# Will this change to a Trainium2 kernel pass its check?

The kernel runs 4 model parts in a row (aimv2, gmlpb, mamba370, rnnt) on the 8 cores of one Trainium2 chip. It is written with Tile and Bass and kept as a source tree under src/, which a build step joins into one file. The check builds it, runs it in the instruction-level simulator with the race detector on, and compares the outputs with a reference. The source before the change passes.

## The change

~~~diff
--- a/src/aimv2/dense.py
+++ b/src/aimv2/dense.py
@@ -1,4 +1,4 @@
-from src.aimv2.down import down_first
+from src.aimv2.down import first_out, first_sums
 from src.aimv2.gate_up import gate_up
 from src.aimv2.project import norm, project
 from src.common.dims import ACT, GELU, LN_EXP, SILU
@@ -35,7 +35,8 @@
         nc.scalar.preload_act_table_set(LN_EXP)
         copied[0].hold(nc.tensor, copied[1])
         k.dve.hold(nc.tensor, ready)
-        *_, ready = down_first(k, 0, k.bank[4])
+        first_sums(k, 0, k.bank[4])
+        ready = first_out(k, 0, k.bank[4])
         turn.tiles([k.bank[b] for b in (5, 7, 3, 6)])
         warm(k, k.bank[0], 4)
         ready = dense_in.norm_in(k, ready, [k.bank[4]])
--- a/src/aimv2/down.py
+++ b/src/aimv2/down.py
@@ -1,33 +1,29 @@
 from src.common.dims import ABC, ALU, D
 from src.common.section import finished
-def down_first(k, n, bank, between=1):
-    nc, pe, dve = k.nc, k.pe, k.dve
-    for f in range(22):
+TILES = 22
+def first_sums(k, n, bank, lo=0, hi=TILES, last_use=False):
+    nc = k.nc
+    for f in range(lo, hi):
         k.stream.ready(nc.tensor, f"down{n}{f // 8}")
-        last = nc.tensor.matmul(bank[0:ABC, :], k["hid"][:, f, 0:ABC], k[f"down{n}{f // 8}"][:, f % 8, :], start=f == 0, stop=f == 21)
-        if f == 21:
-            c = pe(last)
-            for j in range(3):
-                k.stream.release(f"down{n}{j}", pe, c, last=False)
-            pe.hold(nc.vector, c)
-            cols = slice(512 * n, 512 * n + 512)
-            c = dve(nc.vector.tensor_tensor(k["y0_0"][:, cols], bank[0:ABC, :], k["x1_0"][:, cols], ALU.add))
-            finished(k, "y0_0", (dve, c))
-        if f % between == between - 1:
-            yield c if f == 21 else None
-def down_rest(k, bank):
-    nc, pe, dve = k.nc, k.pe, k.dve
-    for f in range(22):
+        last = nc.tensor.matmul(bank[0:ABC, :], k["hid"][:, f, 0:ABC], k[f"down{n}{f // 8}"][:, f % 8, :], start=f == 0, stop=f == TILES - 1)
+    return k.pe(last)
+def first_out(k, n, bank):
+    k.pe.hold(k.nc.vector)
+    cols = slice(512 * n, 512 * n + 512)
+    c = k.dve(k.nc.vector.tensor_tensor(k["y0_0"][:, cols], bank[0:ABC, :], k["x1_0"][:, cols], ALU.add))
+    finished(k, "y0_0", (k.dve, c))
+    return c
+def rest_sums(k, bank):
+    nc = k.nc
+    for f in range(TILES):
         for n in range(2):
             k.stream.ready(nc.tensor, f"down{n}{f // 8}")
-            last = nc.tensor.matmul(bank[D * n:D * n + D, :], k["hid"][:, f, ABC:ABC + D], k[f"down{n}{f // 8}"][:, f % 8, :], start=f == 0, stop=f == 21)
-        if f == 21:
-            c = pe(last)
-            for n in range(2):
-                for j in range(3):
-                    k.stream.release(f"down{n}{j}", pe, c)
-            pe.hold(nc.vector, c)
-            finished(k, "y0_1", (dve, dve(nc.vector.tensor_tensor(k["y0_1"][:], bank[:], k["x1_1"][:], ALU.add))))
-        if f % 2:
-            yield
+            last = nc.tensor.matmul(bank[D * n:D * n + D, :], k["hid"][:, f, ABC:ABC + D], k[f"down{n}{f // 8}"][:, f % 8, :], start=f == 0, stop=f == TILES - 1)
+    c = k.pe(last)
+    for n in range(2):
+        for j in range(3):
+            k.stream.release(f"down{n}{j}", k.pe, c)
+def rest_out(k, bank):
+    k.pe.hold(k.nc.vector)
+    finished(k, "y0_1", (k.dve, k.dve(k.nc.vector.tensor_tensor(k["y0_1"][:], bank[:], k["x1_1"][:], ALU.add))))
 
--- a/src/gmlpb/dense_out.py
+++ b/src/gmlpb/dense_out.py
@@ -1,4 +1,4 @@
-from src.aimv2.down import down_first
+from src.aimv2.down import first_sums
 from src.common.dims import ABC, ALU
 from src.common.feed import warm
 from src.common.section import finished, section
@@ -28,6 +28,5 @@
         warm(k, k.bank[4], 8)
         finished(k, "send4", (dve, norm_in(k, c, k.bank[6])))
         tap_diagonals(k)
-        for _ in down_first(k, 1, k.bank[4], 22):
-            pass
+        first_sums(k, 1, k.bank[7], 10)
 
--- a/src/gmlpb/spatial.py
+++ b/src/gmlpb/spatial.py
@@ -1,5 +1,5 @@
+from src.aimv2.down import first_sums
 from src.common.dims import ABC
-from src.common.feed import warm
 from src.common.section import behind, finished, section
 from src.gmlpb.config import TILE
 def spatial(k):
@@ -26,5 +26,5 @@
         for b in range(4):
             finished(k, f"bank{b}", (pe, pe.n), copied[b])
         behind(k)
-        warm(k, k.bank[4], 10)
+        first_sums(k, 1, k.bank[7], 0, 10)
 
--- a/src/mamba370/mix.py
+++ b/src/mamba370/mix.py
@@ -8,6 +8,7 @@
         k, nc = self.k, self.k.nc
         bank = self.banks[h % 2]
         k.act.hold(nc.tensor, self.exp[h - 2][1] if h > 1 else self.rows)
+        k.dve.hold(nc.tensor, self.columns)
         c = k.pe(nc.tensor.matmul(bank[:], k["heads"][:, h:h + 1].to_broadcast([12, 128]), k["run3"][:], start=True, stop=True))
         self.scaled[h] = (bank, c)
     def fade(self, h):
--- a/src/mamba370/project.py
+++ b/src/mamba370/project.py
@@ -5,7 +5,7 @@
     nc, recv, hT = k.nc, k["recv4"], k["mhT"]
     k.pool(nc.gpsimd.memset(k["pre"][:, :, 0:4], 0.0))
     ready = []
-    for t, (engine, lane) in enumerate(((nc.vector, k.dve), (nc.scalar, k.act), (nc.vector, k.dve), (nc.gpsimd, k.pool))):
+    for t, (engine, lane) in enumerate(((nc.vector, k.dve), (nc.scalar, k.act), (nc.vector, k.dve), (nc.scalar, k.act))):
         copy = engine.copy if engine is nc.scalar else engine.tensor_copy
         ready.append((lane, lane(copy(hT[:, t, 0:480].rearrange("p (i c j) -> p i c j", i=STEPS, c=CORES), recv[:, :, t, 0:A].rearrange("p c (i j) -> p i c j", i=STEPS)))))
     ready.append((k.dve, k.dve(nc.vector.tensor_copy(hT[:, :, 480:512].rearrange("p k (c j) -> p k c j", c=CORES), recv[:, :, :, A:AB].rearrange("p c k j -> p k c j")))))
--- a/src/mamba370/sequence.py
+++ b/src/mamba370/sequence.py
@@ -1,10 +1,11 @@
-from src.aimv2.down import down_rest
-from src.common.feed import Feed, warm
+from src.aimv2.down import first_out, rest_sums
+from src.common.feed import warm
 from src.common.section import behind, finished, section
 from src.mamba370 import link
 from src.mamba370.mix import Mix
 from src.mamba370.project import Project, in_order
 from src.mamba370.steps import running_sum, softplus, step_sizes
+from src.rnnt.loads import biases
 EXP = "exp_and_others"
 def sequence(k):
     nc = k.nc
@@ -12,15 +13,19 @@
         p = Project(k, k.bank[1:3], k.bank[3:5])
         for lane, c in in_order(k):
             lane.hold(nc.tensor, c)
-        ready = step_sizes(k, k.bank[7])
+        ready = step_sizes(k, k.bank[6])
         k.pe.hold(nc.sync)
-        k.stream.issue("mwo10")
+        k.stream.issue("rback0")
         nc.scalar.preload_act_table_set(EXP)
         p.tile(2, nc.vector, k.dve)
         ready = softplus(k, ready)
+        k.dve.hold(nc.sync, first_out(k, 1, k.bank[7]))
+        rows = biases(k, k.io[0])
+        k.stream.issue("mwo10")
         p.tile(3, nc.scalar, k.act)
         p.tile(0, nc.vector, k.dve)
-        mix = Mix(k, k.bank[5:7], running_sum(k, ready, k.bank[7], k.bank[0]))
+        mix = Mix(k, [k.bank[5], k.bank[6]], running_sum(k, ready, k.bank[6], k.bank[0]))
+        k.pool.hold(nc.tensor)
         p.conv(2)
         p.tile(1, nc.scalar, k.act)
         mix.spread(0)
@@ -54,7 +59,8 @@
         mix.join(3)
         mix.product(3, vd)
         end = mix.finish(1, nc.vector, k.dve)
+        finished(k, ["rrow", "bo", "bmd"], (k.io[0], rows))
         finished(k, "send5", (k.dve, end), (k.pool, first))
         behind(k)
-        Feed(down_rest(k, k.bank[0])).drain()
+        rest_sums(k, k.bank[0])
 
--- a/src/rnnt/last.py
+++ b/src/rnnt/last.py
@@ -1,29 +1,27 @@
+from src.aimv2.down import rest_out
 from src.common.dims import LN_EXP, SIGMOID
 from src.common.feed import Feed, warm
 from src.common.section import behind, finished, section
 from src.mamba370 import own
 from src.rnnt.drive import drive
-from src.rnnt.loads import biases
 from src.rnnt.loop import loop
 from src.rnnt.mlp import mlp, residual, statistics
 def last(k):
     nc = k.nc
     with section(k, "last"):
-        rows = biases(k, k.io[2])
         padded = k.pool(nc.gpsimd.memset(k["trC"][:], 0.0))
         nc.scalar.preload_act_table_set(LN_EXP)
         gained, squared = own.gains_out(k)
+        rest_out(k, k.bank[0])
         k.dve.hold(nc.sync, gained[0])
         k.stream.issue("mwo11")
-        first = Feed(own.w_out(k, 0, gained, lambda: k.act.hold(nc.vector, scale), k.bank[0]))
+        first = Feed(own.w_out(k, 0, gained, lambda: k.act.hold(nc.vector, scale), k.bank[2]))
         first.take(4)
         scale = own.sums(k, squared, k.bank[1])
         nc.scalar.preload_act_table_set(SIGMOID)
         first.drain()
         ready = k.dve.n
-        k.io[2].hold(nc.tensor, rows)
         ready = drive(k, ready)
-        k.io[2].hold(nc.vector, rows)
         k.pool.hold(nc.vector, padded)
         k.stream.issue("rup0")
         k.stream.issue("rdn0")
--- a/src/rnnt/plan.py
+++ b/src/rnnt/plan.py
@@ -2,7 +2,7 @@
 from src.common.dims import A, BF16, F32, STEPS
 from src.rnnt.config import DIM, GATES
 PLAN = {
-    "rrow": (W + 16896, [1, GATES], BF16),
+    "rrow": (W, [1, GATES], BF16),
     "rxT": (W + 41760, [128, 4, A], BF16),
     "drive": (W + 42272, [A, 3, DIM], BF16),
     "trT": (W + 45344, [128, STEPS + 1, 128], BF16),
@@ -11,8 +11,8 @@
     "hb": (W + 49184, [128, 128], BF16),
     **{n: (W + 49440 + 512 * i, [128, 128], F32) for i, n in enumerate(("rg", "zg", "ng", "rn", "rn2", "zh", "omz", "nt"))},
     "trC": (W + 53536, [128, 4, 64], BF16),
-    "bo": (W + 19968, [128, 128], BF16),
-    "bmd": (W + 20224, [128, 128], BF16),
+    "bo": (W + 3072, [128, 128], BF16),
+    "bmd": (W + 3328, [128, 128], BF16),
     "x3": (W + 54048, [128, 2, 128], F32),
     "rhn": (W + 55072, [128, 2, 128], BF16),
     "rhT": (W + 55584, [128, 4, 64], BF16),
~~~

## Review

The diff moves rrow to W, bo to W + 3072 and bmd to W + 3328, issues rback0 on sync before mwo10, and loads biases in sequence. This look asks where rback0, mwo10, rrow, bo, bmd and the stream are defined and used in src.

~~~text
$ grep -rnE 'rback|mwo1|"rrow"|"bo"|"bmd"|stream\b.*=|biases|def (issue|ready|release|hold|finished|behind|section)\b' src
src/main.py:25:    k.stream = Stream(k, schedule.LOADS, schedule.SLOT)
src/aimv2/down.py:11:                k.stream.release(f"down{n}{j}", pe, c, last=False)
src/aimv2/dense.py:27:        def behind(g):
src/common/section.py:3:def section(k, name):
src/common/section.py:18:def finished(k, names, *at):
src/common/section.py:21:def behind(k):
src/common/stream.py:25:    def issue(self, upto):
src/common/stream.py:34:    def ready(self, engine, *names):
src/common/stream.py:38:    def release(self, name, lane, count, last=True):
src/common/lanes.py:12:    def hold(self, engine, count=None):
src/mamba370/sequence.py:17:        k.stream.issue("mwo10")
src/mamba370/weights.py:18:    k.stream.release(name, dve, dve(last), last=part > 0)
src/rnnt/drive.py:14:        c = pe(nc.tensor.matmul(ps[0:A, :], k["ones"][0:1, 0:A], k["rrow"][:, 512 * gate:512 * gate + 512], start=False, stop=True))
src/rnnt/last.py:6:from src.rnnt.loads import biases
src/rnnt/last.py:12:        rows = biases(k, k.io[2])
src/rnnt/last.py:17:        k.stream.issue("mwo11")
src/rnnt/loop.py:30:    k.stream.ready(nc.tensor, "rback0", "rback1")
src/rnnt/loop.py:39:                    w = k[f"rback{kt // 2}"][:, kt % 2, gate, 128 * g:128 * g + 128]
src/rnnt/loop.py:68:        k.stream.release(f"rback{h}", pe, pe.n)
src/rnnt/mlp.py:22:    dve(nc.vector.tensor_tensor(x3[:, h, :], k.bank[BANK[h]][:, 0:128], k["bo"][:], ALU.add))
src/rnnt/mlp.py:84:    dve(nc.vector.tensor_tensor(k["x3"][:], k["x3"][:], k["bmd"][:].unsqueeze(1).to_broadcast([128, 2, 128]), ALU.add))
src/rnnt/plan.py:5:    "rrow": (W + 16896, [1, GATES], BF16),
src/rnnt/plan.py:14:    "bo": (W + 19968, [128, 128], BF16),
src/rnnt/plan.py:15:    "bmd": (W + 20224, [128, 128], BF16),
src/rnnt/loads.py:14:GATES += [(f"rback{h}", [128, 2, 3, 512], _gates("rnnt_w_back", h, [(0, 2, 1), (1, 0, 2)])) for h in range(2)]
src/rnnt/loads.py:18:def biases(k, lane):
src/rnnt/loads.py:20:    lane.dma(start(out=k["rrow"][:], in_=k.ins["rnnt_b_in"].unsqueeze(0)))
src/rnnt/loads.py:21:    for t, name in (("bo", "rnnt_b_o"), ("bmd", "rnnt_b_mdown")):
~~~

The grep put the stream in src/common/stream.py with issue at line 25, ready at 34 and release at 38, fed by schedule.LOADS and schedule.SLOT at src/main.py:25. The diff drops last=False releases and moves an issue to rback0, so this look asks how issue, ready and release treat slots and missing releases.

~~~text
$ cat -n src/common/stream.py | sed -n '1,60p'
1	from src.common.arena import RING, SLOT, SLOTS
2	from src.common.lanes import Lane
3	from src.common.section import finished
4	class Stream:
5	    def __init__(self, k, loads, slots):
6	        self.k, self.loads, self.next = k, loads, 0
7	        self.lane = [Lane(k.tc, f"slot{s}") for s in range(SLOTS)]
8	        self.slot = {load[0]: s for load, s in zip(loads, slots, strict=True)}
9	        self.holder, self.freed = {}, set()
10	        self.credit, self.arrival = {}, {}
11	        k.lanes += self.lane
12	        k.loose |= set(self.lane)
13	    def restart(self):
14	        self.credit, self.arrival = {}, {}
15	    def take(self, engine):
16	        name, shape, _ = self.loads[self.next]
17	        s = self.slot[name]
18	        old = self.holder.get(s)
19	        assert old is None or old in self.freed, f"{name} would overwrite {old}, which is still in use"
20	        for lane, count in self.credit.pop(s, ()):
21	            lane.hold(engine, count)
22	        self.holder[s] = name
23	        self.next += 1
24	        return self.k.place(name, RING + SLOT * s, shape)
25	    def issue(self, upto):
26	        k = self.k
27	        while upto not in self.holder.values() or self.holder[self.slot[upto]] != upto:
28	            name, _, parts = self.loads[self.next]
29	            t, lane = self.take(k.nc.sync), self.lane[self.slot[name]]
30	            for where, src in parts(k):
31	                lane.dma(k.nc.sync.dma_start(out=t[where], in_=src))
32	            self.arrival[name] = lane.n
33	            finished(k, name, (lane, lane.n))
34	    def ready(self, engine, *names):
35	        for name in names:
36	            if name in self.arrival:
37	                self.lane[self.slot[name]].hold(engine, self.arrival[name])
38	    def release(self, name, lane, count, last=True):
39	        s = self.slot[name]
40	        arrived = [(self.lane[s], self.arrival[name])] if name in self.arrival else []
41	        finished(self.k, name, *arrived, (lane, count))
42	        if last:
43	            self.credit[s] = ((lane, count),)
44	            self.freed.add(name)
~~~

The grep put the load list and slots in schedule.LOADS and schedule.SLOT, named at src/main.py:25. Given that the changed sequence issues rback0 before mwo10 on sync, this look asks in what order the loads stand and which slots rback0, mwo10 and the down tiles occupy.

~~~text
$ cat -n src/schedule.py | sed -n '1,70p'
1	from src.aimv2 import loads as aimv2_loads
2	from src.aimv2.attention import attention
3	from src.aimv2.dense import dense
4	from src.common import exchange, outputs, vectors
5	from src.common.dims import AB, ABC
6	from src.common.section import section
7	from src.gmlpb import loads as gmlpb_loads
8	from src.gmlpb.dense_out import dense_out
9	from src.gmlpb.spatial import spatial
10	from src.mamba370 import loads as mamba_loads
11	from src.mamba370.sequence import sequence
12	from src.rnnt.last import last
13	from src.rnnt import loads as rnnt_loads
14	LOADS = [*gmlpb_loads.POSITION, *aimv2_loads.FIRST, *mamba_loads.W_IN, *aimv2_loads.DOWN[0], *gmlpb_loads.W_IN, *gmlpb_loads.W_OUT,
15	         *aimv2_loads.DOWN[1], *mamba_loads.W_OUT[0], *rnnt_loads.GATES, *mamba_loads.W_OUT[1], *rnnt_loads.DENSE]
16	SLOT = [*range(14), 1,
17	        0, 2, 3,
18	        4, 5, 6,
19	        7, 8, 9, 10, 11,
20	        12, 13, 1,
21	        0, 2,
22	        7, 8, 9, 10,
23	        11, 3,
24	        7, 8, 0, 2, 11]
25	def run(k):
26	    outs = k.outs
27	    attention(k)
28	    turn = "R e S t -> S e R t"
29	    exchange.send(k, (k["recv1a"][:], k["send1a"][:], turn), (k["recv1b"][:], k["send1b"][:], turn))
30	    with section(k, "vectors"):
31	        vectors.turn(k, k.bank[4:6])
32	    dense(k)
33	    exchange.send(k, (k["recv2"][:], k["gvn"][:].rearrange("p (s f) -> p s f", s=8), "R t S f -> S t R f"))
34	    spatial(k)
35	    exchange.send(k, (k["recv3"][:], k["send3"][:], "R f S q t -> S f R q t"))
36	    dense_out(k)
37	    exchange.send(k, (k["recv4"][:], k["send4"][:], "R p q l -> S p R q l"))
38	    sequence(k)
39	    exchange.send(k, (k["recv5"][:], k["send5"][:], "R p S f l -> S p R f l"))
40	    y1, first, rest = outputs.gather(k, ("y1_all", k["y1"][:]), ("y0_first", k["y0_0"][:]), ("y0_rest", k["y0_1"][:]))
41	    last(k)
42	    outputs.store(k, outs[1], y1, ABC)
43	    y2, = outputs.gather(k, ("y2_all", k["y2"][:]))
44	    outputs.store(k, outs[0], first, ABC)
45	    outputs.store_last(k, outs[0], rest)
46	    outputs.store(k, outs[2], y2, AB)
47	    outputs.store_halves(k, outs[3], outputs.gather_halves(k, k["y3"]))
~~~

Lines 37 to 47 of src/schedule.py place the gather of y0_0 and y0_1 at line 40, before last at line 41, while the diff moves the y0_1 write (rest_out) into last. Slots come from lines 16 to 24, and take asserts release. What do section, finished and behind order between units?

~~~text
$ cat -n src/common/section.py | sed -n '1,60p'
1	from contextlib import contextmanager
2	@contextmanager
3	def section(k, name):
4	    for lane in k.lanes:
5	        lane.restart()
6	    k.stream.restart()
7	    k.used, k.early, done = {}, {}, {}
8	    with k.tc.tile_critical(name=name, done=done):
9	        yield
10	        ends = [(lane, lane.n) for lane in k.lanes if lane.n and lane not in k.loose]
11	        for tensor_name, tensor in k.used.items():
12	            for lane, count in k.early.get(tensor_name, ends):
13	                done.setdefault((lane.sem, count), []).append(tensor[:])
14	        for lane in k.lanes:
15	            if lane.n:
16	                done.setdefault((lane.sem, lane.n), [])
17	    k.used = None
18	def finished(k, names, *at):
19	    for n in [names] if isinstance(names, str) else names:
20	        k.early[n] = at
21	def behind(k):
22	    t = k["scrap"]
23	    k.dve(k.nc.vector.memset(t[0:1, 0:1], 0.0))
24	    k.act(k.nc.scalar.copy(t[32:33, 0:1], k["eps"][32:33, :]))
25	    if k.pool.n:
26	        k.pool.hold(k.nc.gpsimd)
27	        k.pool(k.nc.gpsimd.memset(t[64:65, 0:1], 0.0))
~~~

Line 40 of src/schedule.py calls outputs.gather with y0_1 before line 41 calls last, where the changed source now runs rest_out, the write of y0_1. This look asks which engine and waits gather uses and whether it reads y0_1 at once.

~~~text
$ cat -n src/common/outputs.py | sed -n '1,70p'
1	from src.common import exchange
2	from src.common.dims import A, AB, ABC, BF16, CORES, D, SEQ
3	def on_first(k):
4	    return k.tc.If(k.core == 0)
5	def gather(k, *sources):
6	    out = [k.nc.dram_tensor(name, [CORES, *t.shape], BF16) for name, t in sources]
7	    exchange.send(k, *[(g[:], t, "R p f -> S R p f") for g, (_, t) in zip(out, sources)])
8	    return out
9	def store(k, out, g, rows):
10	    start = k.nc.sync.dma_start
11	    with on_first(k):
12	        start(out=out[0:480, :].rearrange("(i c j) f -> c i (j f)", c=CORES, j=SEQ), in_=g[:, 0:A, :].rearrange("c (i j) f -> c i (j f)", j=SEQ))
13	        start(out=out[480:512, :].rearrange("(c r) f -> c r f", c=8), in_=g[:, A:AB, :])
14	        if rows == ABC:
15	            start(out=out[512:768, :].rearrange("(c r) f -> c r f", c=8), in_=g[:, AB:ABC, :])
16	def gather_halves(k, y3):
17	    out = [k.nc.dram_tensor(f"y3_{h}", [CORES, 32, 512], BF16) for h in range(2)]
18	    exchange.send(k, *[(g[:], y3[:, h, :], "R (j t) f -> S R t (j f);j=4") for h, g in enumerate(out)])
19	    return out
20	def store_halves(k, out, halves):
21	    with on_first(k):
22	        for h, g in enumerate(halves):
23	            rows = out[240 * h:240 * h + 240, :].rearrange("(i c j) f -> c i (j f)", c=CORES, j=SEQ)
24	            k.nc.sync.dma_start(out=rows, in_=g[:, 0:30, :].rearrange("c (i j) f -> c i (j f)", j=SEQ))
25	def store_last(k, out, g):
26	    with on_first(k):
27	        for n in range(2):
28	            k.nc.sync.dma_start(out=out[768:1280, 512 * n:512 * n + 512].rearrange("(c r) f -> c r f", c=8), in_=g[:, D * n:D * n + D, :])
~~~

The gather lines showed that gather passes the y0_1 tile straight to exchange.send, without a deferred write. The section lines showed no mechanism ordering a later section before an earlier read. This look asks how src/main.py resolves a tile name to memory and what k[name] and k.place do on first use.

~~~text
$ cat -n src/main.py | sed -n '1,60p'
1	from src import schedule
2	from src.aimv2.plan import PLAN as AIMV2
3	from src.common.consts import PLAN as CONSTS
4	from src.common.kit import Kit
5	from src.common.stream import Stream
6	from src.common.vectors import PLAN as VECTORS
7	from src.gmlpb.plan import PLAN as GMLPB
8	from src.mamba370.plan import PLAN as MAMBA
9	from src.rnnt.plan import PLAN as RNNT
10	EIGHT = ("core_a", "core_b", "hbm")
11	def input_shard_spec():
12	    return {
13	        "aimv2_w_q": (None, EIGHT),
14	        "aimv2_w_k": (None, EIGHT),
15	        "aimv2_w_v": (None, EIGHT),
16	        "mamba370_w_z": (None, EIGHT),
17	        "mamba370_w_dt": (None, EIGHT),
18	        "mamba370_dt_bias": (EIGHT,),
19	        "mamba370_a_log": (EIGHT,),
20	        "mamba370_skip": (EIGHT,),
21	        "rnnt_h0": (EIGHT, None),
22	    }
23	def tile_stack_aimv2_gmlpb_mamba370_rnnt_kernel(tc, ins, outs):
24	    k = Kit(tc, ins, outs, [CONSTS, VECTORS, AIMV2, GMLPB, MAMBA, RNNT])
25	    k.stream = Stream(k, schedule.LOADS, schedule.SLOT)
26	    schedule.run(k)
~~~

Gather hands y0_1 directly to exchange.send before last runs. This look asks where y0_1, x1_1, hid, scrap and W are placed, where y0_0 and y0_1 are used, and where send and place are defined.

~~~text
$ grep -rnE 'y0_1|y0_0|x1_1|"hid"|"scrap"|^W =|^RING|^[A-Z_0-9]+ = .*(W|RING)|def (send|place|__getitem__|hold|dma|biases|bank|tiles)|"(send5|recv5|recv4|send4|heads|run3|mhT|pre)"' src
src/aimv2/down.py:7:        last = nc.tensor.matmul(bank[0:ABC, :], k["hid"][:, f, 0:ABC], k[f"down{n}{f // 8}"][:, f % 8, :], start=f == 0, stop=f == 21)
src/aimv2/down.py:14:            c = dve(nc.vector.tensor_tensor(k["y0_0"][:, cols], bank[0:ABC, :], k["x1_0"][:, cols], ALU.add))
src/aimv2/down.py:15:            finished(k, "y0_0", (dve, c))
src/aimv2/down.py:23:            last = nc.tensor.matmul(bank[D * n:D * n + D, :], k["hid"][:, f, ABC:ABC + D], k[f"down{n}{f // 8}"][:, f % 8, :], start=f == 0, stop=f == 21)
src/aimv2/down.py:30:            finished(k, "y0_1", (dve, dve(nc.vector.tensor_tensor(k["y0_1"][:], bank[:], k["x1_1"][:], ALU.add))))
src/aimv2/project.py:7:    x0, x1 = k["x1_0"], k["x1_1"]
src/aimv2/project.py:25:    x0, x1, h0, h1 = k["x1_0"], k["x1_1"], k["h2_0"], k["h2_1"]
src/aimv2/plan.py:31:    "x1_1": (W + 4096, [128, 512], F32),
src/aimv2/plan.py:35:    "y0_0": (W + 12352, [ABC, DIM], BF16),
src/aimv2/plan.py:36:    "y0_1": (W + 14400, [128, 512], BF16),
src/aimv2/plan.py:38:    "hid": (W + 32768, [128, 22, OWN], BF16),
src/aimv2/attend.py:49:    def place(self, b):
src/aimv2/gate_up.py:11:    h2T, hid = k["h2T"], k["hid"]
src/schedule.py:14:LOADS = [*gmlpb_loads.POSITION, *aimv2_loads.FIRST, *mamba_loads.W_IN, *aimv2_loads.DOWN[0], *gmlpb_loads.W_IN, *gmlpb_loads.W_OUT,
src/schedule.py:37:    exchange.send(k, (k["recv4"][:], k["send4"][:], "R p q l -> S p R q l"))
src/schedule.py:39:    exchange.send(k, (k["recv5"][:], k["send5"][:], "R p S f l -> S p R f l"))
src/schedule.py:40:    y1, first, rest = outputs.gather(k, ("y1_all", k["y1"][:]), ("y0_first", k["y0_0"][:]), ("y0_rest", k["y0_1"][:]))
src/common/section.py:22:    t = k["scrap"]
src/common/kit.py:7:    def __getitem__(self, b):
src/common/kit.py:26:    def place(self, name, offset, shape, dtype=BF16):
src/common/kit.py:31:    def __getitem__(self, name):
src/common/arena.py:8:RING = 86 * KB
src/common/arena.py:11:EXTRA = RING + SLOT * SLOTS
src/common/arena.py:18:    def place(self, name, offset, shape, dtype=BF16):
src/common/lanes.py:10:    def dma(self, inst):
src/common/lanes.py:12:    def hold(self, engine, count=None):
src/common/consts.py:12:    "scrap": (CONST + 5184, [128, 1], F32),
src/common/consts.py:15:    "heads": (CONST + 6048, [12, 4], BF16),
src/common/consts.py:37:    t, g = k["heads"][:], k.nc.gpsimd
src/common/exchange.py:1:def send(k, *moves):
src/gmlpb/dense_in.py:15:    x, st, xn = k["y0_0"], k["gstats"], k["gxn"]
src/gmlpb/plan.py:5:WPP = [W + 12352, W + 13888, W + 16640, W + 18176, *(EXTRA + 1536 * i for i in range(4))]
src/gmlpb/dense_out.py:26:        c = dve(nc.vector.tensor_tensor(y[:], k.bank[5][0:ABC, :], k["y0_0"][:, 0:512], ALU.add))
src/gmlpb/dense_out.py:29:        finished(k, "send4", (dve, norm_in(k, c, k.bank[6])))
src/gmlpb/position.py:16:    def tiles(self, banks):
src/mamba370/mix.py:11:        c = k.pe(nc.tensor.matmul(bank[:], k["heads"][:, h:h + 1].to_broadcast([12, 128]), k["run3"][:], start=True, stop=True))
src/mamba370/mix.py:48:        k, nc, mix, send, zs = self.k, self.k.nc, self.k["mix"], self.k["send5"], self.k["zs"]
src/mamba370/project.py:5:    nc, recv, hT = k.nc, k["recv4"], k["mhT"]
src/mamba370/project.py:6:    k.pool(nc.gpsimd.memset(k["pre"][:, :, 0:4], 0.0))
src/mamba370/project.py:20:            last = k.nc.tensor.matmul(bank[0:m, :], k["wf"][:, kt, lo:lo + m], k["mhT"][:, kt, :], start=kt == 0, stop=kt == 3)
(56 lines in all)
~~~

The greps showed y0_1 at W + 14400 in src/aimv2/plan.py and WPP bytes at W + 13888 in src/gmlpb/plan.py, and pointed to src/common/kit.py lines 26 to 31. This look asks what k[name] does when a name is first read: does it allocate, and does it free the overlapping tile?

~~~text
$ cat -n src/common/kit.py | sed -n '1,60p'
1	from src.common.arena import Arena
2	from src.common.dims import BF16
3	from src.common.lanes import Lane
4	class Banks:
5	    def __init__(self, k):
6	        self.k = k
7	    def __getitem__(self, b):
8	        if isinstance(b, slice):
9	            return [self[i] for i in range(8)[b]]
10	        if self.k.used is not None:
11	            self.k.used[f"bank{b}"] = self.k.arena.bank[b]
12	        return self.k.arena.bank[b]
13	class Kit:
14	    def __init__(self, tc, ins, outs, plans):
15	        self.tc, self.nc = tc, tc.nc
16	        self.ins, self.outs = {n: t[:] for n, t in ins.items()}, [o[:] for o in outs]
17	        self.arena = Arena(tc.nc)
18	        self.bank = Banks(self)
19	        self.plan = {n: p for plan in plans for n, p in plan.items()}
20	        self.kept, self.used = {}, None
21	        self.core = tc.nc.sync.partition_id()
22	        self.pe, self.act, self.dve, self.pool = self.engine_lanes = [Lane(tc, n) for n in ("pe", "act", "dve", "pool")]
23	        self.io = [Lane(tc, f"io{i}") for i in range(16)]
24	        self.lanes = [*self.engine_lanes, *self.io]
25	        self.loose = set(self.io)
26	    def place(self, name, offset, shape, dtype=BF16):
27	        t = self.kept[name] = self.arena.place(name, offset, shape, dtype)
28	        if self.used is not None:
29	            self.used[name] = t
30	        return t
31	    def __getitem__(self, name):
32	        if name not in self.kept:
33	            return self.place(name, *self.plan[name])
34	        if self.used is not None:
35	            self.used[name] = self.kept[name]
36	        return self.kept[name]
~~~

The grep pointed to send at src/common/exchange.py line 1, which receives y0_1 from gather at src/schedule.py line 40. This look asks which instruction reads the source tile and whether send itself waits on anything.

~~~text
$ cat -n src/common/exchange.py | sed -n '1,30p'
1	def send(k, *moves):
2	    with k.tc.collective(replica_groups=[list(range(8))], shared_outs=[m[0] for m in moves], sems=len(moves)) as cc:
3	        for sem, (out, src, pattern) in zip(cc.sems, moves):
4	            pattern, *sizes = pattern.split(";")
5	            how = "rearrange" if "S" in pattern.split("->")[0] else "repeat"
6	            sizes = {name: int(n) for name, n in (s.split("=") for s in sizes)}
7	            count = cc.remote_dma_broadcast_einops(out, src, remote_sem=sem, sizes=sizes or None, **{how: pattern})
8	            cc.wait_inc(sem, count, acquire=[out])
~~~

The kit lines showed that k[name] places a tile at its first naming, and the exchange lines that send broadcasts the source at line 7, with a wait_inc for the arrivals in out after it at line 8 and no wait written before it. The first naming of y0_1 would then be line 40 of src/schedule.py. Do the libraries refuse, or report at run time, a read of a tile without a writer?

~~~text
$ grep -rnE '[Uu]ninit|[Uu]nwritten|read before|never written|without (a )?writ|no writer|not (been )?written|before it (is|was) written|poison' lib/concourse
(library or docs, not printed)
~~~

Line 27 of src/common/kit.py hands placement to Arena.place, which the earlier grep listed at src/common/arena.py line 18. This look asks whether placing y0_1 at W + 14400 frees the overlapping earlier tile, and whether a tile can be placed twice or released early.

~~~text
$ cat -n src/common/arena.py | sed -n '1,50p'
1	from concourse import mybir
2	from src.common.dims import BF16, F32
3	KB = 1024
4	TOTAL = 206 * KB
5	CONST = 0
6	RECV = 6 * KB
7	WORK = 22 * KB
8	RING = 86 * KB
9	SLOT = 8 * KB
10	SLOTS = 14
11	EXTRA = RING + SLOT * SLOTS
12	class Arena:
13	    def __init__(self, nc):
14	        self.nc = nc
15	        self.slab = nc.alloc_sbuf_tensor("arena", [128, TOTAL], mybir.dt.uint8)
16	        self.base = 16512
17	        self.bank = [nc.alloc_psum_tensor(f"bank{b}", [128, 512], F32) for b in range(8)]
18	    def place(self, name, offset, shape, dtype=BF16):
19	        return self.nc.alloc_sbuf_tensor_at(name, list(shape), dtype, offset=self.base + offset)
~~~

Arena lines 18 to 19 place a named tensor at a fixed offset with no freeing, and the library grep showed a poison fill and a check_uninitialized_reads flag, which do not settle stale bytes. Does the simulator track which tensor last wrote a byte, so that a read of y0_1 over another tensor's bytes is reported?

~~~text
$ grep -rnE 'stale|check_uninit|alias(ed|ing)? (read|tensor|bytes)|another tensor|other tensor|last writ(er|ten)|overwritten by|different tensor|clobber' lib/concourse/bass_interp.py
(library or docs, not printed)
~~~

The last grep matched line 1122 of bass_interp.py, about ending a pass early, so owner tracking by the simulator stays unproven. On the lines read, y0_1 is gathered at src/schedule.py line 40 and written afterwards, within last at line 41. Does the check report that as a bad read?

## Verdict

1. The change splits down_rest: rest_sums stays in sequence, while rest_out, which writes y0_1, moves into last.

2. Before, down.py line 30 wrote y0_1 within sequence, at src/schedule.py line 38. Gather at line 40 followed and broadcast it to y0_rest.

3. Now line 40 still runs before last at line 41. outputs.py lines 5 to 8 pass the tile to exchange.send, whose lines 2 to 8 broadcast at that point; nothing there defers the read. Kit lines 31 to 33 place y0_1 at this first naming, W + 14400, and arena lines 18 to 19 give an address without data. finished (section.py lines 18 to 20) acts on the section in progress and cannot reorder an earlier gather. This hazard fires: the read has no preceding write of y0_1.

4. WPP[1] starts at W + 13888. Stale bytes of another tensor likely lie under y0_1. The library lines read did not show how this is reported; wrong values is the likely alternative.

5. Stream: take lines 17 to 21 refuse an unreleased holder. Issuing rback0 then mwo10 keeps list order. Slots 12, 13 and 1 of down1 do not recur later in SLOT, and the dropped release carried last=False, with which lines 42 to 44 free nothing.

6. Still open: other users of bank 7 between spatial and sequence, tiles sharing W to W + 3584 with rrow, bo and bmd, the io0 wait, and the Mix and projection engine changes. They weigh less than step 3.

Forecast: bad read.

## The check

~~~text
tile_stack_aimv2_gmlpb_mamba370_rnnt.py: 51 modules, 1927 lines
E   concourse.bass_interp.WorkerFailure: Worker process crashed during simulation: 1 (exit code 1), 2 (exit code 1), 3 (exit code 1), 5 (exit code 1), 6 (exit code 1)
E   Worker 1 raised RuntimeError: Attempt to read data for sbuf tensor timed_kernel/y0_1_2745 (id: 181) accessed memory that's potentially conflicting with
E     - timed_kernel/hT_224 (debug: Some(OpDebugInfo(OpDebugInfoData { op_name: None, tensorizer_id: None, filename: Some("tile_stack_aimv2_gmlpb_mamba370_rnnt.py"), lineno: Some(46), bass_funcname: Some("common_arena__Arena.place"), kernel_name: Some("test_tile_stack_aimv2_gmlpb_mamba370_rnnt:timed_kernel"), 
E     - timed_kernel/wpp1_785 (debug: Some(OpDebugInfo(OpDebugInfoData { op_name: None, tensorizer_id: None, filename: Some("tile_stack_aimv2_gmlpb_mamba370_rnnt.py"), lineno: Some(46), bass_funcname: Some("common_arena__Arena.place"), kernel_name: Some("test_tile_stack_aimv2_gmlpb_mamba370_rnnt:timed_kernel"), 
E    [len(self.mem_ids) = 212]
E   caused by RuntimeError: in instruction I-2752: OpDebugInfo(OpDebugInfoData { op_name: None, tensorizer_id: None, filename: Some("tile_stack_aimv2_gmlpb_mamba370_rnnt.py"), lineno: Some(1809), bass_funcname: Some("common_exchange__send"), kernel_name: Some("test_tile_stack_aimv2_gmlpb_mamba370_rnnt:timed_kernel"), 
E   (The other workers' errors are in this exception's `raised`, and on stderr.)
1 failed
~~~

## Finding the cause

The result answered that the check reports it as a bad read: y0_1 read while its bytes belong to hT and wpp1, in exchange send. Moving the y0_rest gather past last keeps rest_out in last, if y0_1 survives there. Which src/rnnt/plan.py tiles cover W + 14400 or x1_1 at W + 4096?

~~~text
$ cat -n src/rnnt/plan.py | sed -n '1,50p'
1	from src.common.arena import WORK as W
2	from src.common.dims import A, BF16, F32, STEPS
3	from src.rnnt.config import DIM, GATES
4	PLAN = {
5	    "rrow": (W, [1, GATES], BF16),
6	    "rxT": (W + 41760, [128, 4, A], BF16),
7	    "drive": (W + 42272, [A, 3, DIM], BF16),
8	    "trT": (W + 45344, [128, STEPS + 1, 128], BF16),
9	    "state0": (W + 48160, [128, 128], F32),
10	    "state1": (W + 48672, [128, 128], F32),
11	    "hb": (W + 49184, [128, 128], BF16),
12	    **{n: (W + 49440 + 512 * i, [128, 128], F32) for i, n in enumerate(("rg", "zg", "ng", "rn", "rn2", "zh", "omz", "nt"))},
13	    "trC": (W + 53536, [128, 4, 64], BF16),
14	    "bo": (W + 3072, [128, 128], BF16),
15	    "bmd": (W + 3328, [128, 128], BF16),
16	    "x3": (W + 54048, [128, 2, 128], F32),
17	    "rhn": (W + 55072, [128, 2, 128], BF16),
18	    "rhT": (W + 55584, [128, 4, 64], BF16),
19	    "rtmp": (W + 56096, [128, 4, 64], F32),
20	    "rhid": (W + 57120, [128, 16, 64], BF16),
21	    "y3": (W + 59168, [128, 2, 128], BF16),
22	    "rstats": (W + 59680, [128, 24], F32),
23	}
~~~

The diff shows src/rnnt/last.py as the file that now calls rest_out and no longer loads the biases. This look asks where rest_out stands against the first writes in bank 0 and where y2 and y3 are written, so that a later gather follows y0_1.

~~~text
$ cat -n src/rnnt/last.py | sed -n '1,60p'
1	from src.aimv2.down import rest_out
2	from src.common.dims import LN_EXP, SIGMOID
3	from src.common.feed import Feed, warm
4	from src.common.section import behind, finished, section
5	from src.mamba370 import own
6	from src.rnnt.drive import drive
7	from src.rnnt.loop import loop
8	from src.rnnt.mlp import mlp, residual, statistics
9	def last(k):
10	    nc = k.nc
11	    with section(k, "last"):
12	        padded = k.pool(nc.gpsimd.memset(k["trC"][:], 0.0))
13	        nc.scalar.preload_act_table_set(LN_EXP)
14	        gained, squared = own.gains_out(k)
15	        rest_out(k, k.bank[0])
16	        k.dve.hold(nc.sync, gained[0])
17	        k.stream.issue("mwo11")
18	        first = Feed(own.w_out(k, 0, gained, lambda: k.act.hold(nc.vector, scale), k.bank[2]))
19	        first.take(4)
20	        scale = own.sums(k, squared, k.bank[1])
21	        nc.scalar.preload_act_table_set(SIGMOID)
22	        first.drain()
23	        ready = k.dve.n
24	        ready = drive(k, ready)
25	        k.pool.hold(nc.vector, padded)
26	        k.stream.issue("rup0")
27	        k.stream.issue("rdn0")
28	        half = []
29	        rest = Feed(own.w_out(k, 1, gained, lambda: None, k.bank[1]))
30	        def between(i):
31	            if rest.take(2) < 2:
32	                k.stream.issue("rdn1")
33	                warm(k, k.bank[3], 4)
34	            if i == 6:
35	                half.append(residual(k, 0, k.dve.n))
36	        def after(i):
37	            if i == 7:
38	                statistics(k, 0, half[0])
39	        end = loop(k, ready, between, after)
40	        nc.scalar.preload_act_table_set(LN_EXP)
41	        end = mlp(k, end)
42	        finished(k, "y3", (k.dve, end))
43	        behind(k)
~~~

The first grep of send5 and pre showed mamba tiles without their offsets. This look asks which mamba tiles of src/mamba370/plan.py, the plan imported at src/main.py line 8, lie over x1_1 at W + 4096, y0_1 at W + 14400 or the rrow bytes from W on.

~~~text
$ cat -n src/mamba370/plan.py | sed -n '1,60p'
1	from src.common.arena import EXTRA, RECV
2	from src.common.arena import WORK as W
3	from src.common.dims import AB, BF16, CORES, F32
4	from src.mamba370.config import DIM, T
5	PLAN = {
6	    "dtap": (W + 41728, [128, 16, 128], BF16),
7	    "hn": (W + 16896, [AB, 512], BF16),
8	    "mjunk": (W + 17920, [AB, 512], BF16),
9	    "send4": (W + 18944, [128, 4, AB], BF16),
10	    "mstats": (W + 64896, [128, 8], F32),
11	    "recv4": (RECV + 8704, [128, CORES, 4, AB], BF16),
12	    "mhT": (W + 20448, [128, 4, T], BF16),
13	    "pre": (W + 24544, [128, 4, 516], BF16),
14	    "u": (W + 28672, [128, 4, T], BF16),
15	    "zs": (W + 9728, [128, 2, T], BF16),
16	    **{n: (EXTRA + 64 * i, [128, 4, 4], F32) for i, n in enumerate(("xb", "ab", "da", "runp"))},
17	    "parts": (EXTRA + 256, [128, 4, 12], BF16),
18	    "run3": (W + 47872, [12, T], BF16),
19	    "th0": (W + 49920, [128, T], BF16),
20	    "th1": (W + 50944, [128, T], BF16),
21	    "runc": (W + 51968, [128, 4, 4], F32),
22	    "dtc": (W + 52032, [128, 4, 4], F32),
23	    "vd": (W + 52096, [128, 4, 4, 64], BF16),
24	    "gtd": (W + 54144, [128, 4, 128], BF16),
25	    "gto": (W + 55168, [128, 768], BF16),
26	    "fdd0": (W + 56704, [128, 4, 128], BF16),
27	    "fdo0": (W + 57728, [128, 768], BF16),
28	    "fdo1": (W + 16896, [128, 768], BF16),
29	    "fdd1": (W + 18432, [128, 4, 128], BF16),
30	    "dg": (W + 59264, [128, 4, 128], F32),
31	    **{f"ltd{i}": (W + 61312 + 1024 * i, [128, 4, 128], BF16) for i in range(2)},
32	    **{f"lto{i}": (W + (63360 if i == 0 else 8192), [128, 768], BF16) for i in range(2)},
33	    "mix": (W + 6144, [128, T], F32),
34	    "send5": (EXTRA + 6144, [128, CORES, 2, AB], BF16),
35	    "recv5": (RECV + 12800, [128, CORES, 2, AB], BF16),
36	    "mg": (W + 24576, [128, 16, AB], BF16),
37	    "sq": (W + 26624, [128, 16, AB], BF16),
38	    "y2": (W + 22528, [AB, DIM], BF16),
39	}
~~~

The failing instruction lies in send, called by gather at line 40 of src/schedule.py before last. This look asks how lines 25 to 47 now read in the changed tree, so that the patch can copy whole lines.

~~~text
$ cat -n src/schedule.py | sed -n '25,47p'
25	def run(k):
26	    outs = k.outs
27	    attention(k)
28	    turn = "R e S t -> S e R t"
29	    exchange.send(k, (k["recv1a"][:], k["send1a"][:], turn), (k["recv1b"][:], k["send1b"][:], turn))
30	    with section(k, "vectors"):
31	        vectors.turn(k, k.bank[4:6])
32	    dense(k)
33	    exchange.send(k, (k["recv2"][:], k["gvn"][:].rearrange("p (s f) -> p s f", s=8), "R t S f -> S t R f"))
34	    spatial(k)
35	    exchange.send(k, (k["recv3"][:], k["send3"][:], "R f S q t -> S f R q t"))
36	    dense_out(k)
37	    exchange.send(k, (k["recv4"][:], k["send4"][:], "R p q l -> S p R q l"))
38	    sequence(k)
39	    exchange.send(k, (k["recv5"][:], k["send5"][:], "R p S f l -> S p R f l"))
40	    y1, first, rest = outputs.gather(k, ("y1_all", k["y1"][:]), ("y0_first", k["y0_0"][:]), ("y0_rest", k["y0_1"][:]))
41	    last(k)
42	    outputs.store(k, outs[1], y1, ABC)
43	    y2, = outputs.gather(k, ("y2_all", k["y2"][:]))
44	    outputs.store(k, outs[0], first, ABC)
45	    outputs.store_last(k, outs[0], rest)
46	    outputs.store(k, outs[2], y2, AB)
47	    outputs.store_halves(k, outs[3], outputs.gather_halves(k, k["y3"]))
~~~

In src/rnnt/plan.py and src/mamba370/plan.py no listed tile starts at W + 14400; bmd starts at W + 3328 in 256 bytes and mix at W + 6144, either side of x1_1. Lines 40, 41 and 43 give the order of the two outputs.gather calls and last; line 47 gathers y3 too. Does the kernel pass with y0_rest gathered beside y2_all?

The message names sbuf tensor y0_1, read in common_exchange__send while its bytes conflict with hT and wpp1. In src/schedule.py line 40 gathers y1, y0_0 and y0_1 into y1_all, y0_first and y0_rest before last runs at line 41. The change deletes the y0_1 addition from the end of down_rest, which ran in sequence at line 38, and calls rest_out(k, k.bank[0]) at line 15 of src/rnnt/last.py instead. Nothing has written y0_1 when line 40 broadcasts it: kit line 33 merely places it at W + 14400, where wpp1 and hT wrote earlier. Moving that addition behind line 40 sets it off, since src/schedule.py was left as it was. The patch gathers y0_1 after last, together with y2.

~~~diff
--- a/src/schedule.py
+++ b/src/schedule.py
@@ -37,10 +37,10 @@
     exchange.send(k, (k["recv4"][:], k["send4"][:], "R p q l -> S p R q l"))
     sequence(k)
     exchange.send(k, (k["recv5"][:], k["send5"][:], "R p S f l -> S p R f l"))
-    y1, first, rest = outputs.gather(k, ("y1_all", k["y1"][:]), ("y0_first", k["y0_0"][:]), ("y0_rest", k["y0_1"][:]))
+    y1, first = outputs.gather(k, ("y1_all", k["y1"][:]), ("y0_first", k["y0_0"][:]))
     last(k)
     outputs.store(k, outs[1], y1, ABC)
-    y2, = outputs.gather(k, ("y2_all", k["y2"][:]))
+    y2, rest = outputs.gather(k, ("y2_all", k["y2"][:]), ("y0_rest", k["y0_1"][:]))
     outputs.store(k, outs[0], first, ABC)
     outputs.store_last(k, outs[0], rest)
     outputs.store(k, outs[2], y2, AB)
~~~

The conflict on y0_1 should disappear, because rest_out precedes its gather, and the kernel likely passes. The remaining risk is a further fault behind it, such as bank 7 being shared between spatial and sequence, which these lines did not rule out.

~~~text
tile_stack_aimv2_gmlpb_mamba370_rnnt.py: 51 modules, 1927 lines
Relative error of output 0 in the simulator: 3.386e-03
Relative error of output 1 in the simulator: 5.303e-03
Relative error of output 2 in the simulator: 7.127e-03
Relative error of output 3 in the simulator: 8.396e-03
1 passed
~~~

The fix was run again with one part left out at a time (lines of the changed kernel):
- src/schedule.py:40: needed; without it: E   ValueError: Tensor name 'y0_rest' already used (TensorDebugInfo(tensor_name='y0_rest', format='NHC', shape=VecI64([8, 128, 512])))
- src/schedule.py:43: needed; without it: E   NameError: name 'rest' is not defined

## Why

The change moved the addition that writes y0_1 out of down_rest, which ran in sequence (src/schedule.py line 38), into rest_out, called at line 15 of src/rnnt/last.py. The gather at src/schedule.py line 40 still broadcast y0_1 before last at line 41. The first naming of y0_1 there placed the tile at W + 14400 without writing it. The run stopped in common_exchange__send: the read of y0_1 conflicted with hT and wpp1. With y0_rest gathered after last, beside y2_all, the kernel passed with the rest of the change in place. The two one-part omission runs stopped on a reused tensor name and an undefined name, so they do not isolate the order further. In these runs, y0_1 gathered ahead of its addition failed, while the addition first and the gather after held.

Read before the verdict: src/common/stream.py:1-60, src/schedule.py:1-70, src/common/section.py:1-60, src/common/outputs.py:1-70, src/main.py:1-60, src/common/kit.py:1-60, src/common/exchange.py:1-30, src/common/arena.py:1-50.
